# Will this change to a Trainium2 kernel pass its check?

The kernel runs 3 model parts in a row (switch, bloom560, glmedge) on the 8 cores of one Trainium2 chip. It is written with Tile and Bass and kept as a source tree under src/, which a build step joins into one file. The check builds it, runs it in the instruction-level simulator with the race detector on, and compares the outputs with a reference. The source before the change passes.

## The change

~~~diff
--- a/src/bloom560/attention.py
+++ b/src/bloom560/attention.py
@@ -2,6 +2,9 @@
 from src.common.kernel import ACTF, ALU
 PHASES = ((0, 0), (1, 0), (0, 1), (1, 1))
 SLOTS = 4
+V = (slice(0, 128), slice(2, 130))
+OWN = (slice(0, 64), slice(63, 127))
+SUM = (64, 127)
 class Phase:
     def __init__(self, k, x, t):
         self.k, self.x, self.t = k, x, t
@@ -69,16 +72,16 @@
             k.act.wait(nc.tensor, t["sent", self.x - 2])
         k.act.wait(nc.tensor, t["exp", s])
         for i in range(first, 4 * c + 4):
-            out = a.bank(6 + self.x % 2)[:, 65 * (i - 4 * c) : 65 * (i - 4 * c) + 65]
+            out = a.bank(6 + self.x % 2)[:, 128 * (i - 4 * c) : 128 * (i - 4 * c) + 128]
             p = a.pt2[:, s % SLOTS, 128 * (i - first) : 128 * (i - first) + 128]
-            last = nc.tensor.matmul(out, p, a.v2[:, j, self.h, :], start=j == 0 and i == first, stop=i == j, skip_group_check=True)
+            last = nc.tensor.matmul(out, p, a.v2[:, j, V[self.h]], start=j == 0 and i == first, stop=i == j, skip_group_check=True)
         t["mix", s] = t["mixed", self.x] = k.pe(last)
     def finish(self):
         k, a, nc, v, dve, bank = self.k, self.k.a, self.k.nc, self.k.nc.vector, self.k.dve, 6 + self.x % 2
-        out = a.bank(bank)[:, 0:260].rearrange("p (u e) -> p u e", u=4)
+        out = a.bank(bank).rearrange("p (u e) -> p u e", u=4)
         k.pe.wait(v, self.t["mixed", self.x])
-        dve.wait(v, dve(v.reciprocal(a.rec2[:, 0:4], out[:, :, 64])))
-        dve.wait(nc.tensor, dve(v.tensor_tensor(a.nat2[:], out[:, :, 0:64], a.rec2[:, 0:4].unsqueeze(2).broadcast_to([128, 4, 64]), op=ALU.mult)))
+        dve.wait(v, dve(v.reciprocal(a.rec2[:, 0:4], out[:, :, SUM[self.h]])))
+        dve.wait(nc.tensor, dve(v.tensor_tensor(a.nat2[:], out[:, :, OWN[self.h]], a.rec2[:, 0:4].unsqueeze(2).broadcast_to([128, 4, 64]), op=ALU.mult)))
         turned = a.bank(bank, dtype=BF)[0:64, 0:512]
         for u in range(4):
             last = nc.tensor.transpose(turned[:, 128 * u : 128 * u + 128], a.nat2[:, u, :], a.ident[:])
--- a/src/bloom560/plan.py
+++ b/src/bloom560/plan.py
@@ -9,7 +9,7 @@
     **stack(
         A0,
         ("y0b", [768], BF), ("z2", [768], BF), ("z2t", [2, 6, 64], BF), ("qa2", [1024], BF), ("ka2", [1024], BF), ("qb2", [1024], BF), ("kb2", [1024], BF),
-        ("vt2", [1024], BF), ("v2", [8, 2, 65], BF), ("pt2", [4, 512], BF), ("nat2", [4, 64], BF), end=A0 + 22_016,
+        ("vt2", [1024], BF), ("v2", [8, 130], BF), ("pt2", [4, 512], BF), ("nat2", [4, 64], BF), end=A0 + 22_016,
     ),
     **stack(A0 + 22_016, ("zall2_0", [8, 6, 64], BF), ("zall2_1", [8, 6, 64], BF), ("mix2", [8, 128], BF), ("got2", [8, 128], BF)),
     **stack(A0 + 22_016, ("hid2", [32, 128], BF), ("h3t", [8, 128], BF), ("z3", [1024], BF)),
--- a/src/bloom560/prepare.py
+++ b/src/bloom560/prepare.py
@@ -14,7 +14,7 @@
     k.dve.wait(v, tick)
     v.memset(a.ka2[64:66, :], 1.0)
     v.memset(a.kb2[0:2, :], 1.0)
-    k.dve(v.memset(a.v2[:, :, :, 64:65], 1.0))
+    k.dve(v.memset(a.v2[:, :, 64::65], 1.0))
 def alongside(k):
     a, g, v, s, pool, dve, act = k.a, k.nc.gpsimd, k.nc.vector, k.nc.scalar, k.pool, k.dve, k.act
     ints = a.alibi2[:, 1, :].bitcast(a.counti.dtype)
--- a/src/bloom560/qkv.py
+++ b/src/bloom560/qkv.py
@@ -24,6 +24,6 @@
     for i in range(4):
         last = nc.tensor.transpose(vt[:, 128 * i : 128 * i + 128], a.vt2[:, 512 * c + 128 * i : 512 * c + 128 * i + 128], a.ident[:])
     pe.wait(s, pe(last))
-    t["v"] = k.act, k.act(s.copy(a.v2[:, 4 * c : 4 * c + 4, :, 0:64], vt.rearrange("p (i h e) -> p i h e", i=4, h=2)))
+    t["v"] = k.act, k.act(s.copy(a.v2[:, 4 * c : 4 * c + 4, :].rearrange("p i (h e) -> p i h e", h=2)[:, :, :, 0:64], vt.rearrange("p (i h e) -> p i h e", i=4, h=2)))
     return t
 
--- a/src/bloom560/sections.py
+++ b/src/bloom560/sections.py
@@ -1,6 +1,6 @@
 from src.bloom560 import attention, front, load, mlp, outproj, prepare, qkv
 from src.common.norm import LN_EXP
-from src.common.order import section
+from src.common.order import finished, section
 from src.common.warm import warm
 from src.glmedge import front as glm_front
 from src.glmedge import load as glm_load
@@ -11,13 +11,15 @@
         k, "bloom_norm",
         pe="ps comb back_in ident z2 vrows wraw2 ba2 wext2 bx2 zeros",
         act="ps y0b mv2 z2t",
-        dve="ps y0b st2 mv2 z2 z2t cols bias2 qa2 qb2 ka2 kb2 v2",
+        dve="ps y0b st2 mv2 z2 cols bias2 qa2 qb2 ka2 kb2 v2",
     ):
         prepare.biases(k)
         warm(k, 6, 6)
         front.norm(k, *combine.combine(k))
+        finished(k, k.dve, "z2t")
         prepare.pad(k)
 def attend(k):
+    nc = k.nc
     with section(
         k, "bloom_attention",
         pe="ps ident wqkv2 zall2_0 zall2_1 vt2 qa2 qb2 ka2 kb2 cc2 future pt2 v2 nat2 zeros",
@@ -26,11 +28,16 @@
         pool="strip3 odd3",
     ):
         glm_front.constants(k)
-        load.load_up(k, (2, 7))
-        load.load_row_biases(k)
-        load.load_down(k, range(2, 7))
-        warm(k, 3, 30)
-        attention.attention(k, lambda c: qkv.project(k, c))
+        def project(c):
+            ticks = qkv.project(k, c)
+            if c:
+                k.pe.wait(nc.sync, k.pe.n)
+                load.load_up(k, (2, 7))
+                load.load_row_biases(k)
+                load.load_down(k, range(2, 5))
+            return ticks
+        warm(k, 3, 20)
+        attention.attention(k, project)
 def feed(k):
     nc = k.nc
     with section(
@@ -39,7 +46,7 @@
         act="ps mv2 shift2 z3 h3t gm2f bm2f hid2 cols y1b r3",
         dve="ps st2 mv2 shift2 z3 h3t gm2f bm2f y1b junk3 r3 odd3 odd3r odd3h x4own strip3 own3 g3 g3f w3g w3u",
     ):
-        late = load.load_down(k, (7,))
+        late = load.load_down(k, (5, 6, 7))
         gain = glm_load.load_gain(k)
         warm(k, 2, 12)
         ticks = outproj.project(k)
--- a/src/common/exchange.py
+++ b/src/common/exchange.py
@@ -22,16 +22,18 @@
             masks = [get_cc_xor_peer_info(arm.logical ^ r, r, node_id_4=arm.node_id_4).peer_dma_mask for r in range(1, 8)]
             cc.wait_inc(cc.sems[0], sum(mask.bit_count() for mask in masks), acquire=[every])
             store()
-def rows_to_rank0(k, tile, out):
+def rows_to_rank0(k, tile, every, out):
     sync, n = k.nc.sync, tile.shape[1]
-    every = k.nc.dram_tensor(f"{tile.display_name}_all", [8, 128, n], BF)
-    rows = out[:, :].rearrange("(b r j) f -> r b j f", b=4, r=8)
+    through_hbm = every is None
+    every = every if every is not None else k.nc.dram_tensor(f"{tile.display_name}_all", [8, 128, n], BF)
+    rows = out[:, :].rearrange("(b r j) f -> b j r f", b=4, r=8)
     def store():
         for b in range(4):
-            sync.dma_start(out=rows[0, b, :, :], in_=tile[32 * b : 32 * b + 32, :])
-        for r in range(1, 8):
-            sync.dma_start(out=rows[r, :, :, :], in_=every[r, :, :].rearrange("(b j) f -> b j f", b=4))
-    to_rank0(k, tile, every[:, :, :], lambda rank: every[rank, :, :], store)
+            sync.dma_start(out=rows[b, :, 0, :], in_=tile[32 * b : 32 * b + 32, :])
+            part = every[1:, 32 * b : 32 * b + 32, :].rearrange("r j f -> j r f") if through_hbm else every[32 * b : 32 * b + 32, 1:, :]
+            sync.dma_start(out=rows[b, :, 1:, :], in_=part)
+    place = (lambda rank: every[rank, :, :]) if through_hbm else (lambda rank: every[:, rank, :])
+    to_rank0(k, tile, every[:, :, :], place, store)
 def columns_to_rank0(k, tile, every, out):
     n = tile.shape[1]
     def store():
--- a/src/common/order.py
+++ b/src/common/order.py
@@ -13,19 +13,21 @@
             self.seen[engine] = tick
     def reset(self):
         self.n, self.seen = 0, {}
+def finished(k, counter, *names):
+    k.early.setdefault((counter.sem, counter.n), []).extend(getattr(k.a, x)[:] for x in names)
 @contextmanager
 def section(k, name, **uses):
     counters = dict(pe=k.pe, act=k.act, dve=k.dve, pool=k.pool)
     for c in counters.values():
         c.reset()
     k.stream.reset()
-    done = {}
+    k.early, done = {}, {}
     with k.tc.tile_critical(name=name, done=done):
         yield
         for which, names in uses.items():
             c = counters[which]
             assert c.n, (name, which)
             done.setdefault((c.sem, c.n), []).extend(getattr(k.a, x)[:] for x in names.split())
-        for key, tensors in k.stream.done.items():
+        for key, tensors in (*k.early.items(), *k.stream.done.items()):
             done.setdefault(key, []).extend(tensors)
 
--- a/src/glmedge/plan.py
+++ b/src/glmedge/plan.py
@@ -3,7 +3,7 @@
     **stack(WO2, ("w3g", [2, 8, 768], BF), ("w3u", [2, 8, 768], BF), end=A0 + 22_016),
     **stack(WU2, ("wd3", [6, 2048], BF)),
     **stack(A0 + 22_016, ("part3", [8, 256], BF), ("parts3", [8, 256], BF)),
-    **stack(WU2 + 24_576, ("y2all", [8, 256], BF)),
+    **stack(WU2 + 24_576, ("y2all", [8, 256], BF), ("y1all", [8, 1024], BF)),
     **stack(A0 + 30_208, ("hid3", [6, 128], BF), ("gate3", [768], F32), ("y2b", [256], BF), ("junk3", [512], BF), ("x4own", [8, 16], BF), end=A0 + 38_400),
     **stack(A0 + 45_088, ("x4", [8, 8, 16], BF)),
     **stack(
--- a/src/schedule.py
+++ b/src/schedule.py
@@ -14,12 +14,12 @@
         exchange(k, [(a.back_in[:], a.back[:])], rearrange=ROWS, sizes=dict(j=16))
         bloom.begin(k)
         exchange(k, [(out[:], a.z2t[:, c, :, :]) for c, out in enumerate((a.zall2_0, a.zall2_1))], repeat="R p k t -> S p R k t")
-        rows_to_rank0(k, a.y0b, k.outs[0])
         bloom.attend(k)
         exchange(k, [(a.got2[:], a.mix2[:])], rearrange=HEADS)
+        rows_to_rank0(k, a.y0b, None, k.outs[0])
         bloom.feed(k)
         exchange(k, [(a.x4[:], a.x4own[:])], repeat="R p k m -> S p R k m")
-        rows_to_rank0(k, a.y1b, k.outs[1])
+        rows_to_rank0(k, a.y1b, a.y1all, k.outs[1])
         glm.feed(k)
         exchange(k, [(a.parts3[:], a.part3[:])], rearrange="R p S f -> S p R f")
         glm.finish(k)
--- a/src/switch/experts.py
+++ b/src/switch/experts.py
@@ -22,9 +22,9 @@
     for c, tick in ready:
         c.wait(nc.tensor, tick)
     for m in range(FT):
-        out, cols = a.bank(5 + m % 2), slice(128 * m, 128 * m + 128)
-        if m >= 2:
-            dve.wait(nc.tensor, ticks[m - 2])
+        out, cols = a.bank((5, 6, 2, 3)[m % 4]), slice(128 * m, 128 * m + 128)
+        if m >= 4:
+            dve.wait(nc.tensor, ticks[m - 4])
         chain(nc, out[:, 0:SLOTS], ((a.w_e_gate[:, t, cols], a.hc[:, t, :]) for t in range(KT)))
         tick = pe(chain(nc, out[:, 256 : 256 + SLOTS], ((a.w_e_up[:, t, cols], a.hc[:, t, :]) for t in range(KT))))
         pe.wait(s, tick)
~~~

## Review

The change touches attention, prepare, qkv, sections, exchange, order, two plans, schedule and experts. The first question is how src/bloom560/attention.py orders its PSUM banks and its start flags.

~~~text
$ cat -n src/bloom560/attention.py | sed -n '1,80p'
1	from src.common.arena import BF
2	from src.common.kernel import ACTF, ALU
3	PHASES = ((0, 0), (1, 0), (0, 1), (1, 1))
4	SLOTS = 4
5	class Phase:
6	    def __init__(self, k, x, t):
7	        self.k, self.x, self.t = k, x, t
8	        self.h, self.c = PHASES[x]
9	        self.q, self.key = (k.a.qb2, k.a.kb2) if self.h else (k.a.qa2, k.a.ka2)
10	        self.tiles, self.keys = range(4 * self.c, 4 * self.c + 4), range(4 * self.c + 4)
11	    def slot(self):
12	        s = self.t["s1"]
13	        self.t["s1"] += 1
14	        if ("read", s - 2) in self.t:
15	            counter, tick = self.t["read", s - 2]
16	            counter.wait(self.k.nc.tensor, tick)
17	        return s, self.k.a.bank(2 * (s % 2), 2)
18	    def score(self, i):
19	        k, a, nc = self.k, self.k.a, self.k.nc
20	        n, (s, out) = 128 * i + 128, self.slot()
21	        for x in range(0, n, 512):
22	            last = nc.tensor.matmul(out[:, x : min(n, x + 512)], self.q[:, 128 * i : 128 * i + 128], self.key[:, x : min(n, x + 512)], start=True, stop=True)
23	        k.pe.wait(nc.vector, k.pe(last))
24	        self.t["read", s] = k.dve, k.dve(nc.vector.tensor_tensor_reduce(
25	            out=out[:, 0:n], in0=out[:, 0:n], in1=a.alibi2[:, self.h, 1024 - n : 1024], scale=-1.0, scalar=3.0e38,
26	            op0=ALU.add, op1=ALU.min, accum_out=a.negm2[:, self.h, i : i + 1],
27	        ))
28	    def terms(self):
29	        a, v, h, dve = self.k.a, self.k.nc.vector, self.h, self.k.dve
30	        own = slice(self.tiles[0], self.tiles[-1] + 1)
31	        dve.wait(v, dve.n)
32	        dve.wait(v, dve(v.tensor_tensor(a.negm2[:, h, own], a.negm2[:, h, own], a.slr2[:, h, own], op=ALU.subtract)))
33	        dve.wait(v, dve(v.tensor_copy(a.cc2[:, h, own, 0], a.negm2[:, h, own])))
34	        self.t["terms", self.x] = dve(v.tensor_tensor(a.cc2[:, h, own, 1], a.negm2[:, h, own], a.cc2[:, h, own, 0], op=ALU.subtract))
35	    def rows(self):
36	        k, a, nc = self.k, self.k.a, self.k.nc
37	        k.dve.wait(nc.tensor, self.t["terms", self.x])
38	        s, out = self.slot()
39	        for i in self.tiles:
40	            last = nc.tensor.matmul(out[0:2, 128 * (i % 4) : 128 * (i % 4) + 128], a.cc2[:, self.h, i, :], a.ident[:], start=True, stop=True)
41	        k.pe.wait(nc.scalar, k.pe(last))
42	        at = 0 if self.h else 64
43	        tick = k.act(nc.scalar.copy(self.q[at : at + 2, 512 * self.c : 512 * self.c + 512], out[0:2, 0:512]))
44	        self.t["read", s] = k.act, tick
45	        self.t["rows", self.x] = tick
46	    def weigh(self, j):
47	        k, a, nc, t, c = self.k, self.k.a, self.k.nc, self.t, self.c
48	        s = t["s2"]
49	        t["s2"] += 1
50	        lo = max(128 * j, 512 * c)
51	        n = 512 * c + 512 - lo
52	        if j == 0:
53	            k.act.wait(nc.tensor, t["rows", self.x])
54	        if s >= 2:
55	            k.act.wait(nc.tensor, t["exp", s - 2])
56	        out, diagonal = a.bank(4 + s % 2)[:, 0:n], 128 * j >= 512 * c
57	        last = nc.tensor.matmul(out, self.key[:, 128 * j : 128 * j + 128], self.q[:, lo : lo + n], start=True, stop=not diagonal)
58	        if diagonal:
59	            last = nc.tensor.matmul(out[:, 0:128], a.ident[:], a.future[:], start=False, stop=True)
60	        k.pe.wait(nc.scalar, k.pe(last))
61	        if s >= SLOTS:
62	            k.pe.wait(nc.scalar, t["mix", s - SLOTS])
63	        t["exp", s] = k.act(nc.scalar.activation(a.pt2[:, s % SLOTS, 0:n], out, ACTF.Exp, bias=a.slr2[:, self.h, j : j + 1]))
64	        self.t[self.x, j] = s
65	    def mix(self, j):
66	        k, a, nc, t, c = self.k, self.k.a, self.k.nc, self.t, self.c
67	        s, first = t[self.x, j], max(j, 4 * c)
68	        if j == 0 and self.x >= 2:
69	            k.act.wait(nc.tensor, t["sent", self.x - 2])
70	        k.act.wait(nc.tensor, t["exp", s])
71	        for i in range(first, 4 * c + 4):
72	            out = a.bank(6 + self.x % 2)[:, 65 * (i - 4 * c) : 65 * (i - 4 * c) + 65]
73	            p = a.pt2[:, s % SLOTS, 128 * (i - first) : 128 * (i - first) + 128]
74	            last = nc.tensor.matmul(out, p, a.v2[:, j, self.h, :], start=j == 0 and i == first, stop=i == j, skip_group_check=True)
75	        t["mix", s] = t["mixed", self.x] = k.pe(last)
76	    def finish(self):
77	        k, a, nc, v, dve, bank = self.k, self.k.a, self.k.nc, self.k.nc.vector, self.k.dve, 6 + self.x % 2
78	        out = a.bank(bank)[:, 0:260].rearrange("p (u e) -> p u e", u=4)
79	        k.pe.wait(v, self.t["mixed", self.x])
80	        dve.wait(v, dve(v.reciprocal(a.rec2[:, 0:4], out[:, :, 64])))
~~~

Lines 71-74 give each query tile one matmul with start set on the first tile of key 0, and the rest of the bank relies on that start. This read asks in which order src/schedule.py runs the sections and exchanges.

~~~text
$ cat -n src/schedule.py | sed -n '1,26p'
1	from src.bloom560 import sections as bloom
2	from src.common.exchange import columns_to_rank0, exchange, rows_to_rank0
3	from src.glmedge import sections as glm
4	from src.switch import sections as switch
5	HEADS, ROWS = "R p S t -> S p R t", "R (S j) a f -> S (R j) a f"
6	def run(k):
7	    a = k.a
8	    with k.tc.manual_schedule():
9	        switch.attend(k)
10	        exchange(k, [(a.got1[:], a.mix1[:])], rearrange=HEADS)
11	        switch.dispatch(k)
12	        exchange(k, [(a.sent_in[:], a.sent[:])], rearrange=ROWS, sizes=dict(j=16))
13	        switch.expert(k)
14	        exchange(k, [(a.back_in[:], a.back[:])], rearrange=ROWS, sizes=dict(j=16))
15	        bloom.begin(k)
16	        exchange(k, [(out[:], a.z2t[:, c, :, :]) for c, out in enumerate((a.zall2_0, a.zall2_1))], repeat="R p k t -> S p R k t")
17	        rows_to_rank0(k, a.y0b, k.outs[0])
18	        bloom.attend(k)
19	        exchange(k, [(a.got2[:], a.mix2[:])], rearrange=HEADS)
20	        bloom.feed(k)
21	        exchange(k, [(a.x4[:], a.x4own[:])], repeat="R p k m -> S p R k m")
22	        rows_to_rank0(k, a.y1b, k.outs[1])
23	        glm.feed(k)
24	        exchange(k, [(a.parts3[:], a.part3[:])], rearrange="R p S f -> S p R f")
25	        glm.finish(k)
26	        columns_to_rank0(k, a.y2b, a.y2all, k.outs[2])
~~~

This read asks whether src/bloom560/front.py writes z2t with the last counted DVE instruction, so that the new finished mark covers it.

~~~text
$ cat -n src/bloom560/front.py | sed -n '1,22p'
1	from src.bloom560.config import EPS, KIN
2	from src.common.arena import BF
3	from src.common.kernel import ACTF, ALU
4	def norm(k, first, rest):
5	    nc, a, v, s, dve, act = k.nc, k.a, k.nc.vector, k.nc.scalar, k.dve, k.act
6	    first[0].wait(v, first[1])
7	    one = dve(v.bn_stats(out=a.st2[:, 0, :], in_=a.y0b[:, 0:256]))
8	    rest[0].wait(v, rest[1])
9	    v.bn_stats(out=a.st2[:, 1, :], in_=a.y0b[:, 256:768])
10	    dve.wait(v, one)
11	    dve.wait(v, dve(v.tensor_copy(a.st2[:, 2, :], a.st2[:, 0, :])))
12	    dve.wait(s, dve(v.bn_aggr(out=a.mv2[:], in_=a.st2[:, 0:3, :])))
13	    act.wait(s, act(s.activation(a.mv2[:, 1:2], a.mv2[:, 1:2], ACTF.Ln, bias=EPS)))
14	    act.wait(v, act(s.activation(a.mv2[:, 1:2], a.mv2[:, 1:2], ACTF.Exp, scale=-0.5)))
15	    dve.wait(nc.tensor, dve(v.tensor_scalar(a.z2[:], a.y0b[:], a.mv2[:, 0:1], a.mv2[:, 1:2], op0=ALU.subtract, op1=ALU.mult)))
16	    for i, (eng, counter, copy) in enumerate(((s, act, s.copy), (v, dve, v.tensor_copy))):
17	        zt = a.bank(2 + i, dtype=BF)[:, 0:384]
18	        for t in range(3):
19	            last = nc.tensor.transpose(zt[:, 128 * t : 128 * t + 128], a.z2[:, 3 * i + t :: KIN], a.ident[:])
20	        k.pe.wait(eng, k.pe(last))
21	        out = a.z2t[:, :, 3 * i : 3 * i + 3, :].rearrange("p c k j -> p k c j")
22	        counter(copy(out, zt.rearrange("p (k c j) -> p k c j", k=3, c=2)))
~~~

This read asks in src/bloom560/prepare.py what pad does on DVE after norm and which tiles it writes.

~~~text
$ cat -n src/bloom560/prepare.py | sed -n '1,63p'
1	from src.bloom560.config import BIG, KIN
2	from src.common import columns
3	from src.common.arena import BF
4	from src.common.kernel import ACTF, ALU
5	def zero(k):
6	    a, g = k.a, k.nc.gpsimd
7	    for tile in (a.gx2, a.bx2):
8	        g.memset(tile[:], 0.0)
9	    return k.pool(g.memset(a.wext2[:, :, 4:6, :], 0.0))
10	def pad(k):
11	    a, v = k.a, k.nc.vector
12	    for tile, rows in ((a.qa2, slice(64, 128)), (a.qb2, slice(0, 64)), (a.ka2, slice(64, 128)), (a.kb2, slice(0, 64))):
13	        tick = k.dve(v.memset(tile[rows, :], 0.0))
14	    k.dve.wait(v, tick)
15	    v.memset(a.ka2[64:66, :], 1.0)
16	    v.memset(a.kb2[0:2, :], 1.0)
17	    k.dve(v.memset(a.v2[:, :, :, 64:65], 1.0))
18	def alongside(k):
19	    a, g, v, s, pool, dve, act = k.a, k.nc.gpsimd, k.nc.vector, k.nc.scalar, k.pool, k.dve, k.act
20	    ints = a.alibi2[:, 1, :].bitcast(a.counti.dtype)
21	    pool.wait(v, pool(g.iota(ints, pattern=[[1, 1024]], base=-896, channel_multiplier=-1)))
22	    dve.wait(v, dve(v.tensor_scalar_mul(a.alibi2[:, 0, :], ints, a.slope2[:, 0:1])))
23	    yield
24	    scaled = dve(v.tensor_scalar_mul(a.alibi2[:, 1, :], ints, a.slope2[:, 1:2]))
25	    pool.wait(v, pool(g.iota(a.counti[:, 0:8], pattern=[[128, 8]], base=0, channel_multiplier=1)))
26	    for h in range(2):
27	        v.tensor_scalar_mul(a.slr2[:, h, :], a.counti[:, 0:8], a.slope2[:, h : h + 1])
28	    yield
29	    dve.wait(g, scaled)
30	    for h in range(2):
31	        out = a.alibi2[:, h, :]
32	        last = g.affine_select(out=out, in_=out, pattern=[[-1, 1024]], compare_op=ALU.is_ge, fill=-BIG, base=896, channel_multiplier=1)
33	    pool(last)
34	    for f, b in ((a.ga2f, a.ga2), (a.gx2f, a.gx2), (a.gm2f, a.gm2)):
35	        v.tensor_copy(f[:], b[:])
36	    cast = dve(v.tensor_copy(a.bm2f[:], a.bm2[:]))
37	    dve.wait(s, cast)
38	    dve.wait(v, cast)
39	    scaled = None
40	    for t in range(KIN + 1):
41	        if scaled is not None:
42	            act.wait(v, scaled)
43	            out = a.wqkv2[0:43, t - 1, :, :]
44	            dve(v.scalar_tensor_tensor(out, a.wext2[0:43, :, t - 1, :], a.gx2f[0:43, t - 1 : t], out, op0=ALU.mult, op1=ALU.add))
45	        if t < KIN:
46	            scaled = act(s.activation(a.wqkv2[:, t, :, :], a.wraw2[:, :, t, :], ACTF.Copy, scale=a.ga2f[:, t : t + 1]))
47	        yield
48	def biases(k):
49	    nc, a, v, pe, dve = k.nc, k.a, k.nc.vector, k.pe, k.dve
50	    pe.wait(v, pe(columns.turn(k, a.bank(7))))
51	    cols = dve(v.tensor_copy(a.cols[:], a.bank(7).bitcast(BF)[:, 0 : columns.NT]))
52	    dve.wait(nc.tensor, cols)
53	    for m in range(3):
54	        out = a.bank(7)[:, m : m + 1]
55	        for t in range(KIN):
56	            nc.tensor.matmul(out, a.wraw2[:, m, t, :], a.ba2[:, t : t + 1], start=t == 0, stop=False)
57	        for t in range(KIN):
58	            last = nc.tensor.matmul(out, a.wext2[0:43, m, t, :], a.bx2[0:43, t : t + 1], start=False, stop=t == KIN - 1)
59	    pe.wait(v, pe(last))
60	    dve.wait(v, cols)
61	    at = columns.AT["bloom560_b_q"]
62	    dve.wait(v, dve(v.tensor_tensor(a.bias2[:, 0:3], a.bank(7)[:, 0:3], a.cols[:, at : at + 3], op=ALU.add)))
63	    dve(v.tensor_scalar(a.bias2[:, 3:4], a.bias2[:, 0:1], 0.125, None, op0=ALU.mult))
~~~

front.py line 22 makes the DVE copy of z2t the last DVE count before pad, and line 16 gives ACT the other half, kept in the act list. The next question is which banks src/bloom560/qkv.py uses, since attention now fills 512 columns of bank 6 or 7.

~~~text
$ cat -n src/bloom560/qkv.py | sed -n '1,28p'
1	from src.bloom560.config import KIN
2	from src.common.arena import BF
3	from src.common.kernel import ACTF, ALU, chain
4	def project(k, c):
5	    nc, a, pe, v, s = k.nc, k.a, k.pe, k.nc.vector, k.nc.scalar
6	    z = (a.zall2_1 if c else a.zall2_0)[:].rearrange("p r k (b j) -> p k b r j", b=2)
7	    cols, t = slice(512 * c, 512 * c + 512), {}
8	    ticks = {}
9	    for m in (1, 0, 2):
10	        bank = a.bank(m)
11	        ticks[m] = pe(chain(nc, bank.rearrange("p (b r j) -> p b r j", b=2, r=8), ((a.wqkv2[:, i, m, :], z[:, i, :, :, :]) for i in range(KIN))))
12	        rows_a, rows_b = slice(0, 64), slice(64, 128)
13	        pe.wait(s, ticks[m])
14	        if m == 2:
15	            vt_tick = k.act(s.activation(a.vt2[:, cols], bank, ACTF.Identity, bias=a.bias2[:, 2:3]))
16	            continue
17	        pe.wait(v, ticks[m])
18	        tile_a, tile_b, bias, scale = (a.ka2, a.kb2, a.bias2[:, 1:2], 1.0) if m else (a.qa2, a.qb2, a.bias2[:, 0:1], 0.125)
19	        first = a.bias2[rows_a, 1:2] if m else a.bias2[rows_a, 3:4]
20	        t["kq"[m == 0] + "a"] = k.act, k.act(s.activation(tile_a[rows_a, cols], bank[rows_a, :], ACTF.Identity, bias=first, scale=scale))
21	        t["kq"[m == 0] + "b"] = k.dve, k.dve(v.tensor_scalar(tile_b[rows_b, cols], bank[rows_b, :], bias[rows_b, :], scale, op0=ALU.add, op1=ALU.mult))
22	    k.act.wait(nc.tensor, vt_tick)
23	    vt = a.bank(3, dtype=BF)[:, 0:512]
24	    for i in range(4):
25	        last = nc.tensor.transpose(vt[:, 128 * i : 128 * i + 128], a.vt2[:, 512 * c + 128 * i : 512 * c + 128 * i + 128], a.ident[:])
26	    pe.wait(s, pe(last))
27	    t["v"] = k.act, k.act(s.copy(a.v2[:, 4 * c : 4 * c + 4, :, 0:64], vt.rearrange("p (i h e) -> p i h e", i=4, h=2)))
28	    return t
~~~

This read asks in src/switch/experts.py what banks 2, 3, 5 and 6 hold and when they are read, since the change now cycles through the four of them.

~~~text
$ cat -n src/switch/experts.py | sed -n '1,69p'
1	from src.common.kernel import ACTF, ALU, chain
2	from src.switch.config import FT, KT, SLOTS
3	from src.switch.outproj import WIDE
4	def compaction(k):
5	    nc, a, pe = k.nc, k.a, k.pe
6	    ticks = []
7	    for bank, tiles in ((2, (0, 1)), (3, (2, 3)), (4, (4,)), (7, (5,))):
8	        outs = {t: a.bank(bank)[:, 256 * (t % 2) : 256 * (t % 2) + SLOTS] for t in tiles}
9	        for t in tiles:
10	            last = chain(nc, outs[t], ((a.sent_in[:, h, t::KT], a.compact[:, h, 0:SLOTS]) for h in range(2)))
11	        on_act = bank in (2, 4)
12	        eng, c = (nc.scalar, k.act) if on_act else (nc.vector, k.dve)
13	        pe.wait(eng, pe(last))
14	        for t in tiles:
15	            scale = a.gm1f[:, t : t + 1]
16	            ins = nc.scalar.activation(a.hc[:, t, :], outs[t], ACTF.Copy, scale=scale) if on_act else nc.vector.tensor_scalar_mul(a.hc[:, t, :], outs[t], scale)
17	            ticks.append((c, c(ins)))
18	    return ticks
19	def gate_up(k, ready, aside):
20	    nc, a, pe, dve, v, s = k.nc, k.a, k.pe, k.dve, k.nc.vector, k.nc.scalar
21	    ticks = []
22	    for c, tick in ready:
23	        c.wait(nc.tensor, tick)
24	    for m in range(FT):
25	        out, cols = a.bank(5 + m % 2), slice(128 * m, 128 * m + 128)
26	        if m >= 2:
27	            dve.wait(nc.tensor, ticks[m - 2])
28	        chain(nc, out[:, 0:SLOTS], ((a.w_e_gate[:, t, cols], a.hc[:, t, :]) for t in range(KT)))
29	        tick = pe(chain(nc, out[:, 256 : 256 + SLOTS], ((a.w_e_up[:, t, cols], a.hc[:, t, :]) for t in range(KT))))
30	        pe.wait(s, tick)
31	        if m >= 2:
32	            dve.wait(s, ticks[m - 2])
33	        k.act.wait(v, k.act(s.activation(a.relu1[:, m % 2, :], out[:, 0:SLOTS], ACTF.Relu)))
34	        ticks.append(dve(v.tensor_tensor(a.hid1[:, m, 0:SLOTS], a.relu1[:, m % 2, :], out[:, 256 : 256 + SLOTS], op=ALU.mult)))
35	        next(aside, None)
36	    return ticks
37	def down(k, hid, zeros):
38	    nc, a, pe = k.nc, k.a, k.pe
39	    k.pool.wait(nc.tensor, zeros)
40	    done = []
41	    for (lo, hi), low, high in zip(WIDE, (2, 3), (4, 7)):
42	        first, second = a.bank(low)[:, 0 : hi - lo], a.bank(high)[:, 0 : hi - lo]
43	        for m in range(FT):
44	            k.dve.wait(nc.tensor, hid[m])
45	            last = nc.tensor.matmul(first, a.hid1[:, m, 0:128], a.w_e_down[:, m, lo:hi], start=m == 0, stop=m == FT - 1)
46	        pe.wait(nc.scalar, pe(last))
47	        done.append((k.act, k.act(nc.scalar.copy(a.eo[:, 0, lo:hi], first))))
48	        for m in range(FT):
49	            part = second[64 * (m % 2) : 64 * (m % 2) + 64, :]
50	            last = nc.tensor.matmul(part, a.hid1[:, m, 128:192], a.w_e_down[:, m, lo:hi], start=m < 2, stop=m >= FT - 2)
51	        pe.wait(nc.vector, pe(last))
52	        done.append((k.dve, k.dve(nc.vector.tensor_copy(a.eo[:, 1, lo:hi], second))))
53	    return done
54	def expand(k, hid, done):
55	    nc, a, pe, dve = k.nc, k.a, k.pe, k.dve
56	    dve.wait(nc.tensor, hid[FT - 1])
57	    for (lo, hi), ready, banks in zip(WIDE, (done[:2], done[2:]), ((5, 6), (3, 3))):
58	        for c, tick in ready:
59	            c.wait(nc.tensor, tick)
60	        for h in range(2):
61	            out = a.bank(banks[h])[:, (hi - lo) * h * (lo > 0) : (hi - lo) * (h * (lo > 0) + 1)]
62	            last = chain(nc, out, ((a.expand[:, s, h, :], a.eo[:, s, lo:hi]) for s in range(2)))
63	            if lo == 0:
64	                eng, c, copy = (nc.vector, dve, nc.vector.tensor_copy) if h else (nc.scalar, k.act, nc.scalar.copy)
65	                pe.wait(eng, pe(last))
66	                c(copy(a.back[:, h, lo:hi], out))
67	        if lo:
68	            pe.wait(nc.scalar, pe(last))
69	            k.act(nc.scalar.copy(a.back[:, :, lo:hi], a.bank(3).rearrange("p (h f) -> p h f", h=2)))
~~~

This read asks in src/switch/sections.py what runs around experts.

~~~text
$ cat -n src/switch/sections.py | sed -n '40,102p'
40	        k.pool.wait(nc.tensor, early)
41	        ready, last = {}, {}
42	        for i in range(4):
43	            front.turn(k, got_x, ready, i)
44	            front.square(k, got_x, i, last)
45	        rb0, r0 = front.rstd(k, 0, last)
46	        nc.vector.wait_ge(*got_c)
47	        gain = k.dve(nc.vector.tensor_copy(a.ga1f[:], a.ga1[:]))
48	        folded = qkv.fold_gain(k, got_w, gain, (0, 1))
49	        for i in range(4, 8):
50	            front.turn(k, got_x, ready, i)
51	            front.square(k, got_x, i, last)
52	        k.pool.wait(nc.vector, zeros)
53	        qkv.project_qk(k, 0, ready, folded, rb0)
54	        rb1, r1 = front.rstd(k, 1, last)
55	        folded_v = qkv.fold_gain(k, got_w, gain, (2,))
56	        qkv.project_qk(k, 1, ready, folded, rb1)
57	        qkv.query_b(k)
58	        constants.build_rows(k, late)
59	        masked = route.masks(k, got_g)
60	        nc.vector.wait_ge(*got_m)
61	        k.dve(nc.vector.tensor_copy(a.gm1f[:], a.gm1[:]))
62	        v0 = qkv.project_v(k, 0, folded_v, r0, ones, ready[6])
63	        v1 = qkv.project_v(k, 1, folded_v, r1, ones, ready[7])
64	        read = route.read_counts(k, route.count(k, masked, v0))
65	        started = route.starts(k, read)
66	        route.sender(k, read)
67	        route.receiver(k, started)
68	        ready = [(k.dve, read), (k.act, v1), (k.pool, late)]
69	        attention.attention(k, {"ready": ready, "zeros": zeros, "bias": got_b})
70	def dispatch(k):
71	    a = k.a
72	    with section(
73	        k, "switch_dispatch",
74	        pe="ps ident selg compact xo got1 wo1 sel h1 rhl zeros",
75	        act="ps junk_s rr sent",
76	        dve="ps comb expand ncmax cnt flag h1 rr rhl sent",
77	    ):
78	        route.turn(k)
79	        route.overflow(k)
80	        warm(k, 6, 12)
81	        outproj.select(k, outproj.project(k))
82	def expert(k):
83	    nc, a = k.nc, k.a
84	    with section(
85	        k, "switch_experts",
86	        pe="ps sent_in compact hc w_e_gate w_e_up hid1 w_e_down expand eo zeros",
87	        act="ps gm1f hc relu1 eo back wraw2 ga2f wqkv2",
88	        dve="ps gm1f hc relu1 hid1 eo back alibi2 slope2 slr2 counti ga2 gx2 gm2 bm2 ga2f gx2f gm2f bm2f wqkv2 wext2",
89	        pool="hid1 alibi2 counti",
90	    ):
91	        tail = k.pool(nc.gpsimd.memset(a.hid1[:, :, experts.SLOTS :], 0.0))
92	        warm(k, 5, 12)
93	        ready = experts.compaction(k)
94	        k.pe.wait(nc.sync, k.pe.n)
95	        bloom_load.load_up(k, range(3, 7))
96	        aside = prepare.alongside(k)
97	        hid = experts.gate_up(k, ready, aside)
98	        k.pe.wait(nc.sync, k.pe.n)
99	        bloom_load.load_down(k, range(2))
100	        for _ in aside:
101	            pass
102	        experts.expand(k, hid, experts.down(k, hid, tail))
~~~

experts.py line 41 gives down bank 2 first, and lines 43-45 make its start matmul wait, of the hid ticks, for hid[0] alone; gate_up would now also use bank 2, with PE's waits in its loop reaching ticks[m - 4]. The question is the value of FT in src/switch/config.py, which decides the last bank 2 tile.

~~~text
$ cat -n src/switch/config.py | sed -n '1,6p'
1	T, D, F, E = 1024, 768, 1536, 8
2	KT = D // 128
3	FT = F // 128
4	EPS = 1e-6
5	SLOTS = 176
6	WINDOW = 32
~~~

This read asks in src/common/order.py what a counter's wait emits.

~~~text
$ cat -n src/common/order.py | sed -n '1,30p'
1	from contextlib import contextmanager
2	class Counter:
3	    def __init__(self, tc, name, engine):
4	        self.sem, self.engine, self.n = tc.alloc_semaphore(name), engine, 0
5	        self.seen = {}
6	    def __call__(self, ins, by=1):
7	        ins.then_inc(self.sem, by)
8	        self.n += by
9	        return self.n
10	    def wait(self, engine, tick):
11	        if tick > self.seen.get(engine, 0):
12	            engine.wait_ge(self.sem, tick)
13	            self.seen[engine] = tick
14	    def reset(self):
15	        self.n, self.seen = 0, {}
16	@contextmanager
17	def section(k, name, **uses):
18	    counters = dict(pe=k.pe, act=k.act, dve=k.dve, pool=k.pool)
19	    for c in counters.values():
20	        c.reset()
21	    k.stream.reset()
22	    done = {}
23	    with k.tc.tile_critical(name=name, done=done):
24	        yield
25	        for which, names in uses.items():
26	            c = counters[which]
27	            assert c.n, (name, which)
28	            done.setdefault((c.sem, c.n), []).extend(getattr(k.a, x)[:] for x in names.split())
29	        for key, tensors in k.stream.done.items():
30	            done.setdefault(key, []).extend(tensors)
~~~

FT is 1536 // 128, so 12, and tile m = 10 falls in bank 2, since 10 % 4 is 2; Counter.wait emits only a tick not yet seen. Which bounds has WIDE, and what do the waits of nc.tensor look like?

~~~text
$ grep -rnE 'WIDE|def chain|nc\.tensor\.wait_ge|wait\(nc\.tensor' src
src/bloom560/mlp.py:11:            act.wait(nc.tensor, ticks[g - 4])
src/bloom560/mlp.py:15:                    ready[t][0].wait(nc.tensor, ready[t][1])
src/bloom560/mlp.py:29:            k.act.wait(nc.tensor, ticks[m // 4])
src/bloom560/mlp.py:31:                nc.tensor.wait_ge(*late[m // 4])
src/bloom560/front.py:15:    dve.wait(nc.tensor, dve(v.tensor_scalar(a.z2[:], a.y0b[:], a.mv2[:, 0:1], a.mv2[:, 1:2], op0=ALU.subtract, op1=ALU.mult)))
src/bloom560/outproj.py:33:    dve.wait(nc.tensor, first)
src/bloom560/outproj.py:34:    act.wait(nc.tensor, second)
src/bloom560/attention.py:37:        k.dve.wait(nc.tensor, self.t["terms", self.x])
src/bloom560/attention.py:53:            k.act.wait(nc.tensor, t["rows", self.x])
src/bloom560/attention.py:55:            k.act.wait(nc.tensor, t["exp", s - 2])
src/bloom560/attention.py:69:            k.act.wait(nc.tensor, t["sent", self.x - 2])
src/bloom560/attention.py:70:        k.act.wait(nc.tensor, t["exp", s])
src/bloom560/attention.py:81:        dve.wait(nc.tensor, dve(v.tensor_tensor(a.nat2[:], out[:, :, 0:64], a.rec2[:, 0:4].unsqueeze(2).broadcast_to([128, 4, 64]), op=ALU.mult)))
src/bloom560/attention.py:113:            counter.wait(nc.tensor, tick)
src/bloom560/prepare.py:52:    dve.wait(nc.tensor, cols)
src/bloom560/qkv.py:22:    k.act.wait(nc.tensor, vt_tick)
src/switch/experts.py:3:from src.switch.outproj import WIDE
src/switch/experts.py:23:        c.wait(nc.tensor, tick)
src/switch/experts.py:27:            dve.wait(nc.tensor, ticks[m - 2])
src/switch/experts.py:39:    k.pool.wait(nc.tensor, zeros)
src/switch/experts.py:41:    for (lo, hi), low, high in zip(WIDE, (2, 3), (4, 7)):
src/switch/experts.py:44:            k.dve.wait(nc.tensor, hid[m])
src/switch/experts.py:56:    dve.wait(nc.tensor, hid[FT - 1])
src/switch/experts.py:57:    for (lo, hi), ready, banks in zip(WIDE, (done[:2], done[2:]), ((5, 6), (3, 3))):
src/switch/experts.py:59:            c.wait(nc.tensor, tick)
src/switch/sections.py:40:        k.pool.wait(nc.tensor, early)
src/switch/route.py:19:    k.dve.wait(nc.tensor, masked)
src/switch/route.py:20:    k.act.wait(nc.tensor, free)
src/switch/route.py:35:    k.dve.wait(nc.tensor, read)
src/switch/front.py:12:    nc.tensor.wait_ge(*got[i])
src/switch/front.py:14:        ready[i - 4][0].wait(nc.tensor, ready[i - 4][1])
src/switch/front.py:38:    pool.wait(nc.tensor, terms)
src/switch/outproj.py:5:WIDE = ((0, 512), (512, 768))
src/switch/outproj.py:9:    for lo, hi in WIDE:
src/switch/outproj.py:11:    for lo, hi in WIDE:
src/switch/outproj.py:30:    for (lo, hi), tick in zip(WIDE, cast):
src/switch/outproj.py:31:        dve.wait(nc.tensor, tick)
src/switch/outproj.py:37:    dve.wait(nc.tensor, dve(v.tensor_tensor(a.rhl[:, 1:2], a.rr[:, 0:1], a.rhl[:, 0:1], op=ALU.subtract)))
src/switch/attention.py:12:            k.dve.wait(nc.tensor, self.t["max", n - 2])
src/switch/attention.py:35:        k.act.wait(nc.tensor, self.t["exp", n])
(58 lines in all)
~~~

This read asks in src/common/kernel.py whether chain emits any wait beyond those named at the call.

~~~text
$ cat -n src/common/kernel.py | sed -n '1,25p'
1	import concourse.bass as bass
2	from concourse import mybir
3	from src.common.order import Counter
4	from src.common.stream import Stream
5	ALU, ACTF, AX = mybir.AluOpType, mybir.ActivationFunctionType, mybir.AxisListType
6	CORES = [list(range(8))]
7	class Kernel:
8	    def __init__(self, tc, ins, outs, arena):
9	        self.tc, self.nc, self.ins, self.outs, self.a = tc, tc.nc, ins, outs, arena
10	        nc = self.nc
11	        self.pe, self.act = Counter(tc, "pe", nc.tensor), Counter(tc, "act", nc.scalar)
12	        self.dve, self.pool = Counter(tc, "dve", nc.vector), Counter(tc, "pool", nc.gpsimd)
13	        self.stream = Stream(tc)
14	        self.pid = nc.vector.partition_id()
15	        self.half = self.pid % 2
16	    def find_index(self):
17	        self.pid_s = self.nc.sync.partition_id()
18	        self.half_s = self.pid_s % 2
19	def src(ap, offset, *dims):
20	    return bass.AP(ap, offset, [list(d) for d in dims])
21	def chain(nc, out, pairs):
22	    pairs = list(pairs)
23	    for i, (lhsT, rhs) in enumerate(pairs):
24	        last = nc.tensor.matmul(out, lhsT, rhs, start=i == 0, stop=i == len(pairs) - 1)
25	    return last
~~~

kernel.py lines 21-25 show that chain adds no wait, and switch/outproj.py line 5 gives columns 0:512 to the first down pass in bank 2. The open question is what the check reports for bank 2.

## Verdict

1. gate_up would cycle banks 5, 6, 2, 3 instead of 5, 6. FT is 12 (switch/config.py lines 1-3), so m = 10 takes bank 2 (10 % 4 = 2).
2. For m = 10, ACT reads bank 2 (experts.py line 33), then DVE (line 34, ticks[10]).
3. PE's last gate_up wait is at m = 11, for ticks[11 - 4] = ticks[7]. down starts in bank 2 (line 41), columns 0:512, waiting for tail (a Pool memset, sections.py line 91) and hid[0], already seen (order.py line 11). hid[10] is awaited ten matmul steps later. PE's start matmul is therefore unordered against both reads. Before, gate_up left bank 2 alone. compaction's reads there are covered by line 23. This likely fires.
4. Bank 3 in down comes after the hid[11] wait: closed. relu1 keeps lines 31-32: closed.
5. Attention: slices 0:128 and 2:130 put own columns at 0:64 and 63:127, sums at 64 and 127; four 128-column tiles fill the bank. project uses banks 0-3 (qkv.py lines 10, 23): closed.
6. z2t: front.py line 22 makes DVE's last count the copy; ACT's half stays listed: closed.

Forecast: data race.

## The check

~~~text
tile_stack_switch_bloom560_glmedge.py: 38 modules, 1495 lines
E   concourse.bass_interp.WorkerRaceCondition: Worker process crashed during simulation: 1 (exit code 1), 2 (exit code 1), 3 (exit code 1), 4 (exit code 1), 5 (exit code 1), 6 (exit code 1), 7 (exit code 1), 8 (exit code 1)
E   Worker 1 raised bass_rust.PsumBankConflict: PSUM bank conflict (core 0): PE WRITE(ps) and the earlier DVE READ(ps) both use PSUM bank 2, partitions 0-31, and nothing orders them: the earlier instruction is DVE instruction #127 and engine PE is only synchronized with DVE instructions through #122. Two engines may not access one 2048-byte PSUM bank within the same 32-partition quadrant at the same time, reads included and whether or not their bytes overlap (here partitions 0-127 on DVE and 0-127 on PE): the bank is one single-ported RAM per partition and the hardware does not arbitrate. On trn2 the NEFF runs to completion and NRT reports TRAINIUM_NC_ERROR_TYPE_PSUM_COLLISION (NRT_EXEC_COMPLETED_WITH_ERR, code 1004), a colliding read can return corrupted data and a colliding Activation or DVE write is mostly dropped; measured for every pairing of a PE write, an Activation read or write and a DVE read or write in one block, clean across quadrants and across banks. Order the two with a semaphore wait, or put them on different banks. (neuron-cc's scheduler fences such pairs, in a pass 
E   Prior Instruction I-1530 : DVE TensorTensor wait:S[act]>=62 out=[dt.bfloat16@timed_kernel/hid1_140_set+1920:[[2304, 128], [1, 176]]] in=[dt.float32@timed_kernel/relu1_143_set:[[352, 128], [1, 176]], dt.float32@ps_set+1280:[[4096, 128], [1, 176]]] op=AluOpType.mult  update:S[dve]++1 layer=timed_kernel
E   Current Instruction I-1553 :  PE Matmult wait:S[load9]>=32 out=[dt.float32@ps_set+1024:[[4096, 128], [1, 512]]] in=[dt.bfloat16@timed_kernel/w_e_down_109_set:[[9216, 128], [1, 512]], dt.bfloat16@timed_kernel/hid1_140_set:[[2304, 128], [1, 128]]] start_tensor_calc=True stop_tensor_calc=False tile_size=(128, 128) tile_position=(0, 0)  layer=timed_kernel
E   Prior READ AP: PhysicalAccessPattern(ap=[[4096, 128], [1, 176]], offset=1280, dtype=dt.float32, dynamic_ap_info=None, memref='ps', memsetref='ps_set', shape_register=None, bass_ap=None)
E   Current WRITE AP: PhysicalAccessPattern(ap=[[4096, 128], [1, 512]], offset=1024, dtype=dt.float32, dynamic_ap_info=None, memref='ps', memsetref='ps_set', shape_register=None, bass_ap=None)
E   Prior Instruction Traceback:
E     File "test_sim_stack_switch_bloom560_glmedge.py", line 1161, in test_tile_stack_switch_bloom560_glmedge
E       _rtest()
E     File "test_sim_stack_switch_bloom560_glmedge.py", line 867, in test_tile_stack_switch_bloom560_glmedge
E       _ret = tile_stack_switch_bloom560_glmedge_kernel(tc, ins, outs)
E     File "src/main.py:29, in tile_stack_switch_bloom560_glmedge_kernel
E       schedule__run(k)
E     File "src/schedule.py:13, in schedule__run
E       switch_sections__expert(k)
E     File "src/switch/sections.py:97, in switch_sections__expert
E       hid = switch_experts__gate_up(k, ready, aside)
E     File "src/switch/experts.py:34, in switch_experts__gate_up
E       ticks.append(dve(v.tensor_tensor(a.hid1[:, m, 0:switch_config__SLOTS], a.relu1[:, m % 2, :], out[:, 256 : 256 + switch_config__SLOTS], op=common_kernel__ALU.mult)))
E   Current Instruction Traceback:
E     File "test_sim_stack_switch_bloom560_glmedge.py", line 1161, in test_tile_stack_switch_bloom560_glmedge
E       _rtest()
E     File "test_sim_stack_switch_bloom560_glmedge.py", line 867, in test_tile_stack_switch_bloom560_glmedge
E       _ret = tile_stack_switch_bloom560_glmedge_kernel(tc, ins, outs)
E     File "src/main.py:29, in tile_stack_switch_bloom560_glmedge_kernel
E       schedule__run(k)
E     File "src/schedule.py:13, in schedule__run
E       switch_sections__expert(k)
E     File "src/switch/sections.py:102, in switch_sections__expert
E       switch_experts__expand(k, hid, switch_experts__down(k, hid, tail))
E     File "src/switch/experts.py:45, in switch_experts__down
E       last = nc.tensor.matmul(first, a.hid1[:, m, 0:128], a.w_e_down[:, m, lo:hi], start=m == 0, stop=m == switch_config__FT - 1)
E   (The other workers' errors are in this exception's `raised`, and on stderr.)
1 failed
~~~

## Finding the cause

The run reported a PSUM bank conflict in bank 2, so the answer was data race: DVE instruction 127 reads, while PE is synchronized through 122. The question for this run is whether starting down in bank 4 removes the conflict.

The message names a PE write to PSUM bank 2 at experts.py line 45 and an earlier DVE read of the same bank at line 34, with PE synchronized with DVE through instruction 122 and the read being 127. The change's bank tuple (5, 6, 2, 3)[m % 4] puts tile m = 10 of 12 in bank 2. PE's last wait in gate_up is at m = 11 for ticks[7]. down then starts its first product in bank 2, and its wait for hid[0] has already been seen, so neither ACT's relu nor DVE's multiply of m = 10 is ordered before the start matmul. In gate_up bank 4 is not used, and compaction's read of bank 4 is in ready, which PE awaits at the start of gate_up (lines 22-23). Bank 2 for the second product comes after the wait for hid[11].

~~~diff
--- a/src/switch/experts.py
+++ b/src/switch/experts.py
@@ -38,7 +38,7 @@
     nc, a, pe = k.nc, k.a, k.pe
     k.pool.wait(nc.tensor, zeros)
     done = []
-    for (lo, hi), low, high in zip(WIDE, (2, 3), (4, 7)):
+    for (lo, hi), low, high in zip(WIDE, (4, 3), (2, 7)):
         first, second = a.bank(low)[:, 0 : hi - lo], a.bank(high)[:, 0 : hi - lo]
         for m in range(FT):
             k.dve.wait(nc.tensor, hid[m])
~~~

The first down product goes to bank 4, whose reader finished before gate_up, and bank 2 is written after all twelve hid ticks have been awaited. The conflict likely disappears and the check likely passes; the moved output exchanges remain the part least covered by lines read.

~~~text
tile_stack_switch_bloom560_glmedge.py: 38 modules, 1495 lines
Relative error of output 0 in the simulator: 4.050e-03
Relative error of output 1 in the simulator: 6.750e-03
Relative error of output 2 in the simulator: 8.001e-03
1 passed
~~~

## Why

In src/switch/experts.py the changed gate_up puts tile m = 10 of 12 in PSUM bank 2, where ACT and then DVE read it. PE's last DVE wait in gate_up, at m = 11, is for ticks[7]. down then issues its first start matmul into bank 2 after a wait for hid[0] that adds nothing, so the DVE read for m = 10 is unordered against it. The check raised PsumBankConflict between lines 34 and 45, with PE synchronized through DVE instruction 122 and the read being 127. Swapping banks 2 and 4 in down's line 41, with nothing else altered, passed.

In these runs, down's first matmul failed in a bank whose last gate_up read came after the DVE tick PE had awaited, and held in a bank that gate_up left unused.

Read before the verdict: src/bloom560/attention.py:1-80, src/schedule.py:1-26, src/bloom560/front.py:1-22, src/bloom560/prepare.py:1-63, src/bloom560/qkv.py:1-28, src/switch/experts.py:1-69, src/switch/sections.py:40-102, src/switch/config.py:1-6, src/common/order.py:1-30, src/common/kernel.py:1-25.
